# Will this change to a Trainium2 kernel pass its check?

The kernel runs 3 model parts in a row (falcon3, mt5d, qwen306) on the 8 cores of one Trainium2 chip. It is written with Tile and Bass and kept as a source tree under src/, which a build step joins into one file. The check builds it, runs it in the instruction-level simulator with the race detector on, and compares the outputs with a reference. The source before the change passes.

## The change

~~~diff
--- a/src/common/consts.py
+++ b/src/common/consts.py
@@ -20,7 +20,7 @@
         self.gap = take("gap", [128, 128], F32)
         self.ident_f, self.ident = take("ident_f", [128, 128], F32), take("ident", [128, 128], BF16)
         self.ones_f, self.ones = take("ones_f", [128, 128], F32), take("ones", [128, 128], BF16)
-        self.causal = take("causal", [128, 256], F32)
+        self.causal = take("causal", [128, 128], BF16)
         self.turn = take("turn", [128, 128], F32)
         self.pair = take("pair", [128, 16], F32)
         self.zero = take("zero", [128, 512], BF16)
@@ -65,7 +65,6 @@
         g.memset(self.ones_f[:], 1.0)
         g.memset(self.ones[:], 1.0)
         self.ones_in = line.up(g.memset(self.eps[:], EPS))
-        g.memset(self.causal[:, 0:128], 0.0)
         self.iotas = line.up(g.iota(self.key_at[:], [[1, 192]], base=0, channel_multiplier=0, allow_small_or_imprecise_dtypes=True))
         for q in range(4):
             rows = self.pair[32 * q:32 * q + 32, :]
@@ -83,7 +82,7 @@
     def make_rest(self, k):
         v = k.dve
         k.V.wait(self.iotas)
-        v.tensor_scalar(self.causal[:, 128:256], self.gap[:], 0.0, NEG, ALU.is_gt, ALU.mult)
+        v.tensor_scalar(self.causal[:], self.gap[:], 0.0, NEG, ALU.is_gt, ALU.mult)
         minus = k.V.up(v.tensor_scalar(self.turn[:], self.gap[:], -64.0, -1.0, ALU.is_equal, ALU.mult))
         k.V.wait(minus)
         v.scalar_tensor_tensor(self.turn[:], self.gap[:], 64.0, self.turn[:], ALU.is_equal, ALU.add)
--- a/src/falcon3/attention.py
+++ b/src/falcon3/attention.py
@@ -7,14 +7,14 @@
     b = k.bank[t]
     k.P.wait(p.q_in, p.k_in)
     for d in range(2):
-        mm = k.pe.matmul(b[:, 0:n], p.q[:, d, 128 * t:128 * t + 128], p.k[:, d, 0:n], start=d == 0, stop=d == 1)
+        k.pe.matmul(b[:, 0:n], p.q[:, d, 128 * t:128 * t + 128], p.k[:, d, 0:n], start=d == 0, stop=d == 1)
+    mm = k.pe.matmul(b[:, n - 128:n], c.ident[:], c.causal[:], start=False, stop=True, skip_group_check=True)
     m = p.small[:, 4 + 4 * t:5 + 4 * t]
     k.V.wait(k.P.up(mm))
-    k.V.wait(k.V.up(k.dve.tensor_tensor(p.s[t][:, 0:n], b[:, 0:n], c.causal[:, 256 - n:256], ALU.add)))
-    k.V.wait(k.V.up(k.dve.reduce_max(m, p.s[t][:, 0:n], X)))
+    k.V.wait(k.V.up(k.dve.reduce_max(m, b[:, 0:n], X)))
     k.A.wait(k.V.up(k.dve.tensor_scalar(m, m, -SCALE, None, ALU.mult)))
     r = p.small[:, 5 + 4 * t:6 + 4 * t]
-    return k.A.up(k.act.activation(p.p[t][:, 0:n], p.s[t][:, 0:n], ACT.Exp, bias=m, scale=SCALE, accum_out=r))
+    return k.A.up(k.act.activation(p.p[t][:, 0:n], b[:, 0:n], ACT.Exp, bias=m, scale=SCALE, accum_out=r))
 def weigh(k, t, exps):
     p = k.f
     n = 128 * (t + 1)
@@ -40,7 +40,7 @@
 def start(k):
     p = k.f
     p.exps = [scores(k, t) for t in range(2)]
-    k.section.uses("A", *p.s)
+    k.section.uses("P", k.c.causal)
 def first(k):
     p = k.f
     p.rows = [weigh(k, t, p.exps[t]) for t in range(2)]
--- a/src/falcon3/plan.py
+++ b/src/falcon3/plan.py
@@ -43,7 +43,6 @@
         self.ssq = W.take("f_ssq", [1, 256], F32, (F_WO, F_FFN))
         self.diag2 = W.take("f_diag2", [128, 2, 128], F32, (F_WO, F_FFN))
         T = a.region("S", 17, 4)
-        self.s = [T.take(f"f_s{t}", [128, 256], F32, (F_ATT, F_ATT)) for t in range(2)]
         self.p = [T.take(f"f_p{t}", [128, 256], BF16, (F_ATT, F_ATT)) for t in range(2)]
         self.pT = [T.take(f"f_pT{t}", [128, 2, 128], BF16, (F_ATT, F_ATT)) for t in range(2)]
         self.hid = a.region("S", 0).take("f_hid", [128, 8, 256], BF16, (F_FFN, M_QKV))
--- a/src/mt5d/attention.py
+++ b/src/mt5d/attention.py
@@ -1,6 +1,6 @@
 from src.common import softmax
 from src.common.arena import BF16
-from src.common.kernel import ALU, X
+from src.common.kernel import X
 from src.common.warm import warm
 from src.mt5d.config import SCALE
 def scores(k, g):
@@ -11,17 +11,16 @@
         h = 4 * g + i
         half = slice(64 * (h % 2), 64 * (h % 2) + 64)
         keys = p.k_all[half, :, 24 * (h // 2):24 * (h // 2) + 24]
-        mm = k.pe.matmul(b[32 * i:32 * i + 32, 0:192].rearrange("p (r n) -> p r n", r=8), p.q[half, h // 2, :], keys, start=True, stop=True)
-    return k.P.up(mm)
-def masked(k, g, full):
+        k.pe.matmul(b[32 * i:32 * i + 32, 0:192].rearrange("p (r n) -> p r n", r=8), p.q[half, h // 2, :], keys, start=True, stop=True)
+    return k.P.up(k.pe.matmul(b[:, 0:192], k.c.ident[:], p.mask[:], start=False, stop=True, skip_group_check=True))
+def exps(k, g, full):
     p = k.m
-    split = "p (r u n) -> p r u n"
+    rows = k.bank[g][:, 0:192]
+    m, r = p.small[:, 2 * g:2 * g + 1], p.small[:, 2 * g + 1:2 * g + 2]
     k.V.wait(full)
-    k.V.wait(k.V.up(k.dve.tensor_tensor(p.s[g][:].rearrange("p (u r n) -> p r u n", u=2, r=8), k.bank[g][:, 0:192].rearrange(split, r=8, u=2),
-                                        p.mask[:].rearrange(split, r=8, u=2), ALU.add)))
-    m, r = p.small[:, 2 * g:2 * g + 1], p.small[:, 2 * g + 1:2 * g + 2]
-    ready = softmax.shift(k, m, SCALE, k.V.up(k.dve.reduce_max(m, p.s[g][:], X)))
-    return softmax.exps(k, p.p[g][:], p.s[g][:], m, SCALE, r, ready)
+    ready = softmax.shift(k, m, SCALE, k.V.up(k.dve.reduce_max(m, rows, X)))
+    out = p.p[g][:].rearrange("p (u r n) -> p r u n", u=2, r=8)
+    return softmax.exps(k, out, rows.rearrange("p (r u n) -> p r u n", r=8, u=2), m, SCALE, r, ready)
 def turned(k, g, rows):
     p = k.m
     b = k.bank[3 + g].bitcast(BF16)
@@ -34,11 +33,11 @@
 def first(k):
     p = k.m
     full = [scores(k, g) for g in range(3)]
-    exps = [masked(k, g, full[g]) for g in range(3)]
-    p.rows = [softmax.divide(k, p.p[g][:], p.small[:, 2 * g + 1:2 * g + 2], exps[g]) for g in range(3)]
+    done = [exps(k, g, full[g]) for g in range(3)]
+    p.rows = [softmax.divide(k, p.p[g][:], p.small[:, 2 * g + 1:2 * g + 2], done[g]) for g in range(3)]
     warm(k, 7, 7)
-    k.section.uses("P", p.q, p.k_all)
-    k.section.uses("VA", *p.s, *p.p, p.mask, p.small, *k.bank[0:3])
+    k.section.uses("P", p.q, p.k_all, p.mask, k.c.ident)
+    k.section.uses("VA", *p.p, p.small, *k.bank[0:3])
 def second(k):
     p = k.m
     rows = p.rows
--- a/src/mt5d/plan.py
+++ b/src/mt5d/plan.py
@@ -38,12 +38,11 @@
         self.r = S.take("m_r", [128, 32], F32, live)
         self.q = S.take("m_q", [128, 6, 32], BF16, live)
         self.mix = S.take("m_mix", [128, 6, 32], BF16, live)
-        self.mask = S.take("m_mask", [128, 192], F32, live)
+        self.mask = S.take("m_mask", [128, 192], BF16, live)
         self.small = S.take("m_small", [128, 16], F32, live)
         S = a.region("S", 13, 8)
         self.k = S.take("m_k", [128, 6, 24], BF16, (M_QKV, M_SELF))
         self.v = S.take("m_v", [32, 768], BF16, (M_QKV, M_SELF))
-        self.s = [S.take(f"m_s{i}", [128, 192], F32, (M_SELF, M_SELF)) for i in range(3)]
         self.p = [S.take(f"m_p{i}", [128, 192], BF16, (M_SELF, M_SELF)) for i in range(3)]
         self.pT = [S.take(f"m_pT{i}", [96, 2, 128], BF16, (M_SELF, M_SELF)) for i in range(3)]
         S = a.region("S", 13, 8)
~~~

## Review

The change moves the masks of the falcon3 and mt5d attention into matmuls that accumulate in PSUM. Which lines of src/ name the causal tile, the mask tile, the identity tile or the section uses?

~~~text
$ grep -rnE 'causal|mask|\.ident\b|section\.uses|def uses' src
src/schedule.py:32:        k.section.uses("PVAG", *k.c.all)
src/schedule.py:79:        qkv.mask(k)
src/schedule.py:83:        k.section.uses("VA", p.small)
src/schedule.py:114:        k.section.uses("V", p.hn)
src/schedule.py:134:        k.section.uses("G", p.qpad, p.qrow, p.sum2)
src/qwen306/attention.py:16:    k.section.uses("P", p.qrow, p.k, p.qpad, p.kT)
src/qwen306/attention.py:17:    k.section.uses("V", p.s2, c.pair, n)
src/qwen306/attention.py:34:    k.pe.transpose(b[0:16, 512:640], p.p[:, 512:528], c.ident[:])
src/qwen306/attention.py:36:        full = k.pe.transpose(b[:, 128 * t:128 * t + 128], p.p[:, 128 * t:128 * t + 128], c.ident[:])
src/qwen306/attention.py:50:    k.section.uses("P", p.p, p.pT, p.v, p.v_past, p.mix, c.ident)
src/qwen306/attention.py:51:    k.section.uses("AV", p.small, k.bank[0], o, k.bank[6])
src/qwen306/ffn.py:9:    k.section.uses("P", w, src)
src/qwen306/ffn.py:10:    k.section.uses("A", b)
src/qwen306/ffn.py:17:    k.section.uses("P", parts_in, k.c.ident)
src/qwen306/ffn.py:18:    k.section.uses("VPA", p.x, out, b)
src/qwen306/ffn.py:31:    k.section.uses("P", p.gate, p.up, p.h)
src/qwen306/ffn.py:32:    k.section.uses("V", p.g, p.act, p.r, p.hid, b)
src/qwen306/ffn.py:40:            full = k.pe.transpose(b[0:16, 128 * i:128 * i + 128], p.y2T[:, 4 * h + i, :], c.ident[:])
src/qwen306/ffn.py:45:    k.section.uses("P", p.y2T, c.ident)
src/qwen306/ffn.py:46:    k.section.uses("VA", p.y2r, *(k.bank[i] for i in banks))
src/qwen306/cache.py:13:                full = k.pe.transpose(ps[:, 128 * t:128 * t + 128], p.k_rows[:, b, t, :], k.c.ident[:])
src/qwen306/cache.py:17:        k.section.uses("P", p.k_rows, k.c.ident)
src/qwen306/cache.py:18:        k.section.uses("VA", p.kT, *(k.bank[i] for i in banks))
src/qwen306/qkv.py:14:    k.section.uses("P", k.m.next_in, k.c.ident)
src/qwen306/qkv.py:15:    k.section.uses("VAG", p.x0, p.x)
src/qwen306/qkv.py:16:    k.section.uses("V", b)
src/qwen306/qkv.py:33:    k.section.uses("P", p.wq, p.wk, p.wv, p.h)
src/qwen306/qkv.py:68:    k.section.uses("P", p.usq, p.v, p.qpad, p.qrow, c.turn, c.ones_f)
src/qwen306/qkv.py:69:    k.section.uses("VA", p.u, p.ur, p.t, p.q, p.k, p.r, p.col, c.cols, c.eps, k.bank[2], k.bank[3], n, r)
src/common/products.py:12:        mm = k.pe.matmul(bank[:, 0:width], k.c.ident[:], parts(s), start=s == 0, stop=s == 7 and last is None)
src/common/products.py:14:        mm = k.pe.matmul(bank[:, 0:width], k.c.ident[:], last, start=False, stop=True)
src/common/warm.py:5:    k.section.uses("P", k.c.zero, k.bank[bank])
src/common/lines.py:34:    def uses(self, engines, *tensors):
src/common/stream.py:22:        self.k.section.uses("P", tensor)
src/common/stream.py:26:        self.k.section.uses("P", *tensors)
src/common/consts.py:21:        self.ident_f, self.ident = take("ident_f", [128, 128], F32), take("ident", [128, 128], BF16)
src/common/consts.py:23:        self.causal = take("causal", [128, 256], F32)
src/common/consts.py:33:        self.all = (self.gap, self.ident_f, self.ident, self.ones_f, self.ones, self.causal, self.turn, self.pair,
src/common/consts.py:62:        v.tensor_scalar(self.ident[:], self.gap[:], 0.0, None, ALU.is_equal)
src/common/consts.py:68:        g.memset(self.causal[:, 0:128], 0.0)
(114 lines in all)
~~~

The list showed 40 of 114 lines, with causal set in src/common/consts.py and qkv.mask(k) at src/schedule.py:79. What does src/schedule.py order, and where are the constants, the mask and the attention sections issued?

~~~text
$ cat -n src/schedule.py | sed -n '1,80p'
1	from src.common.consts import Consts
2	from src.common.exchange import Exchange
3	from src.common.kernel import Kernel
4	from src.common.lines import Section
5	from src.common.norms import Columns
6	from src.common.warm import warm
7	from src.falcon3 import attention, down, ffn, front, load, plan, reduce, wo
8	from src.mt5d import attention as m_attention, config as m_config, cross, ffn as m_ffn, load as m_load, memory, out, plan as m_plan, qkv, reduce as m_reduce
9	from src.qwen306 import attention as q_attention, cache, config as q_config, ffn as q_ffn, load as q_load, plan as q_plan, qkv as q_qkv
10	LN_EXP, SILU, GELU = "natural_log_exp_and_others", "silu_and_others", "gelu_apprx_tanh_and_others"
11	def tables(k, name):
12	    k.act.preload_act_table_set(name)
13	def falcon3(k):
14	    p = k.f
15	    with Section(k):
16	        tables(k, LN_EXP)
17	        k.rank = k.pe.partition_id()
18	        load.x(k)
19	        k.c.make(k)
20	        load.gain(k)
21	        load.turn_rows(k)
22	        k.c.load(k)
23	        k.c.load_core(k)
24	        load.qkv(k)
25	        load.wo(k)
26	        load.gate_up(k, 0)
27	        k.c.make_rest(k)
28	        front.run(k, attention.start)
29	        front.own_x(k)
30	        warm(k, 7, 2)
31	        attention.first(k)
32	        k.section.uses("PVAG", *k.c.all)
33	    attention.send(k, 0)
34	    with Section(k):
35	        attention.second(k)
36	    attention.send(k, 1)
37	    with Section(k):
38	        warm(k, 4, 14)
39	    for t in range(2):
40	        with Section(k):
41	            if t == 0:
42	                k.w.hold_sent(p.mix[1])
43	                load.gate_up(k, 1, "gate")
44	            wo.run(k, t)
45	        wo.send(k, t)
46	    with Section(k):
47	        wo.squares(k)
48	        wo.residual(k)
49	        warm(k, 4, 20)
50	    wo.send_squares(k)
51	    wo.send_residual(k)
52	    with Section(k):
53	        k.w.hold_for(p.x1_all[0])
54	        load.gate_up(k, 1, "up")
55	        ffn.start(k, 0)
56	    with Section(k):
57	        ffn.start(k, 1)
58	        k.w.depth = 6
59	        for group in (2, 3):
60	            load.gate_up(k, group)
61	        load.down(k)
62	        m_load.first(k, "kvq")
63	        m_load.memory(k)
64	        m_load.second(k)
65	        ffn.finish(k, lambda: tables(k, SILU))
66	        down.first(k)
67	        down.product(k, (4, 5))
68	    down.send(k, 0)
69	def mt5d(k):
70	    p = k.m
71	    with Section(k):
72	        down.product(k, range(6, 13))
73	        k.w.depth = 4
74	        k.w.hold(k.f.tile_in[9])
75	        m_load.third(k)
76	    with Section(k):
77	        tables(k, LN_EXP)
78	        qkv.begin(k, reduce.add_up(k, 0, 4, k.V))
79	        qkv.mask(k)
80	        down.product(k, (13,))
~~~

The list showed def uses at src/common/lines.py:34. What do the up, wait and uses calls of src/common/lines.py do with semaphores and tiles?

~~~text
$ cat -n src/common/lines.py | sed -n '1,80p'
1	class Counter:
2	    def __init__(self, k, name):
3	        self.sem, self.n, self.base = k.tc.alloc_semaphore(name), 0, 0
4	        k.counters.append(self)
5	    def up(self, ins, by=1):
6	        ins.then_inc(self.sem, by)
7	        self.n += by
8	        return self, self.n
9	class Line(Counter):
10	    def __init__(self, k, eng, name):
11	        super().__init__(k, name)
12	        self.eng, self.seen, self.name = eng, {}, name
13	    def wait(self, *marks):
14	        for m in marks:
15	            if m is None:
16	                continue
17	            who, n = m
18	            if n > who.base and n > self.seen.get(who, 0):
19	                self.eng.wait_ge(who.sem, n - who.base)
20	                self.seen[who] = n
21	class Section:
22	    def __init__(self, k):
23	        self.k, self.done, self.rest = k, {}, {}
24	    def __enter__(self):
25	        for c in self.k.counters:
26	            c.base = c.n
27	        self.body = self.k.tc.tile_critical(done=self.done)
28	        self.body.__enter__()
29	        self.k.section = self
30	        return self
31	    def finish(self, mark, *tensors):
32	        who, n = mark
33	        self.done.setdefault((who.sem, n - who.base), []).extend(t[:] for t in tensors)
34	    def uses(self, engines, *tensors):
35	        for t in tensors:
36	            self.rest.setdefault(id(t), (t, set()))[1].update(engines)
37	    def __exit__(self, *exc):
38	        if exc[0] is None:
39	            for c in self.k.counters:
40	                if c.n > c.base:
41	                    self.finish((c, c.n))
42	            for t, engines in self.rest.values():
43	                lines = [getattr(self.k, e) for e in engines]
44	                lines = [c for c in lines if c.n > c.base]
45	                assert lines, f"no engine of {engines} has a mark here: {t.name}"
46	                for c in lines:
47	                    self.finish((c, c.n), t)
48	        self.k.section = None
49	        return self.body.__exit__(*exc)
~~~

Engine V fills causal in make_rest and ident at src/common/consts.py:62, and a wait is skipped where Line.seen or the section base covers the mark. In src/falcon3/attention.py, which waits precede the score matmul, and does one cover the V write of causal and ident?

~~~text
$ cat -n src/falcon3/attention.py | sed -n '1,80p'
1	from src.common.arena import BF16
2	from src.common.kernel import ACT, ALU, X
3	from src.falcon3.config import SCALE
4	def scores(k, t):
5	    p, c = k.f, k.c
6	    n = 128 * (t + 1)
7	    b = k.bank[t]
8	    k.P.wait(p.q_in, p.k_in)
9	    for d in range(2):
10	        mm = k.pe.matmul(b[:, 0:n], p.q[:, d, 128 * t:128 * t + 128], p.k[:, d, 0:n], start=d == 0, stop=d == 1)
11	    m = p.small[:, 4 + 4 * t:5 + 4 * t]
12	    k.V.wait(k.P.up(mm))
13	    k.V.wait(k.V.up(k.dve.tensor_tensor(p.s[t][:, 0:n], b[:, 0:n], c.causal[:, 256 - n:256], ALU.add)))
14	    k.V.wait(k.V.up(k.dve.reduce_max(m, p.s[t][:, 0:n], X)))
15	    k.A.wait(k.V.up(k.dve.tensor_scalar(m, m, -SCALE, None, ALU.mult)))
16	    r = p.small[:, 5 + 4 * t:6 + 4 * t]
17	    return k.A.up(k.act.activation(p.p[t][:, 0:n], p.s[t][:, 0:n], ACT.Exp, bias=m, scale=SCALE, accum_out=r))
18	def weigh(k, t, exps):
19	    p = k.f
20	    n = 128 * (t + 1)
21	    r = p.small[:, 5 + 4 * t:6 + 4 * t]
22	    k.V.wait(exps)
23	    k.V.wait(k.V.up(k.dve.reciprocal(r, r)))
24	    return k.V.up(k.dve.tensor_scalar(p.p[t][:, 0:n], p.p[t][:, 0:n], r, None, ALU.mult))
25	def mixed(k, t, rows):
26	    p, c = k.f, k.c
27	    b = k.bank[2 + t].bitcast(BF16)
28	    k.P.wait(rows)
29	    for j in range(t + 1):
30	        full = k.pe.transpose(b[:, 128 * j:128 * j + 128], p.p[t][:, 128 * j:128 * j + 128], c.ident[:])
31	    k.V.wait(k.P.up(full))
32	    turned = k.V.up(k.dve.tensor_copy(p.pT[t][:, 0:t + 1, :], b[:, 0:128 * (t + 1)].rearrange("p (j n) -> p j n", n=128)))
33	    k.P.wait(turned, p.v_in)
34	    o = k.bank[4 + t]
35	    for d in range(2):
36	        for j in range(t + 1):
37	            mm = k.pe.matmul(o[:, 128 * d:128 * d + 128], p.v[:, j, d::2], p.pT[t][:, j, :], start=j == 0, stop=j == t)
38	    k.A.wait(k.P.up(mm))
39	    return k.A.up(k.act.copy(p.mix[t][:], o[:, 0:256]))
40	def start(k):
41	    p = k.f
42	    p.exps = [scores(k, t) for t in range(2)]
43	    k.section.uses("A", *p.s)
44	def first(k):
45	    p = k.f
46	    p.rows = [weigh(k, t, p.exps[t]) for t in range(2)]
47	    k.section.finish(mixed(k, 0, p.rows[0]), p.mix[0])
48	    k.section.uses("P", p.p[0], p.pT[0])
49	    k.section.finish(p.rows[1], p.p[1])
50	    k.section.uses("VA", *k.bank[0:3], k.bank[4], k.bank[6], k.bank[7])
51	def second(k):
52	    p = k.f
53	    k.section.finish(mixed(k, 1, p.rows[1]), p.mix[1])
54	    k.section.uses("P", p.p[1], p.pT[1], p.v, k.c.ident)
55	    k.section.uses("VA", k.bank[3], k.bank[5])
56	def send(k, t):
57	    k.x.gather(k.f.mix_all[t][:], k.f.mix[t][:], "R p f -> S p R f")
~~~

src/schedule.py:79 calls qkv.mask in the mt5d part. In src/mt5d/qkv.py, which engine writes the mask tile, in which steps and dtype, and with which marks?

~~~text
$ cat -n src/mt5d/qkv.py | sed -n '1,80p'
1	from src.common.kernel import ACT, ALU
2	from src.common.products import columns, plain
3	def begin(k, y0):
4	    p = k.m
5	    src = k.f.y0T[:, 0:6, :]
6	    p.norm.begin(src, "mt5d_g_a", y0, p.h)
7	    k.G.wait(y0)
8	    p.x_in = k.G.up(k.pool.tensor_copy(p.x[:], src))
9	    k.section.uses("AVG", k.f.y0T, p.x)
10	def mask(k):
11	    c = k.c
12	    k.dve.tensor_scalar(k.m.mask[:], c.key_at[:], c.core[:, 0:1], -1.0e30, ALU.is_gt, ALU.mult)
13	    k.section.uses("V", k.m.mask, c.key_at, c.core)
14	def factored(k, out, bank, full, factor):
15	    n = out.shape[2]
16	    k.V.wait(full, factor)
17	    b = k.bank[bank][:, 0:192].rearrange("p (i n) -> p i n", i=6)[:, :, 0:n]
18	    return k.V.up(k.dve.tensor_tensor(out, b, k.m.r[:, 0:n].unsqueeze(1).to_broadcast([128, 6, n]), ALU.mult))
19	def keys_values(k, factor):
20	    p = k.m
21	    k.P.wait(p.norm.ready, *p.w_in["wk"])
22	    keys = factored(k, p.k[:], 6, columns(k, k.bank[6], p.wk, p.h, 6, 6, 32, plain), factor)
23	    col = p.small[0:32, 15:16]
24	    for bank, lo, hi in ((7, 0, 512), (5, 512, 768)):
25	        b = k.bank[bank]
26	        k.P.wait(*p.w_in["wv"])
27	        for j in range(6):
28	            mm = k.pe.matmul(b[0:32, 0:hi - lo], p.h[:, j, :], p.wv[:, j, lo:hi], start=j == 0, stop=j == 5)
29	        full = k.P.up(mm)
30	        if bank == 7:
31	            k.V.wait(full, factor)
32	            k.V.up(k.dve.tensor_scalar(p.v[:, lo:hi], b[0:32, 0:hi - lo], col, None, ALU.mult))
33	        else:
34	            k.A.wait(full, factor)
35	            k.A.up(k.act.activation(p.v[:, lo:hi], b[0:32, 0:hi - lo], ACT.Copy, scale=col))
36	    k.section.uses("P", p.h, p.wk, p.wv)
37	    k.section.finish(keys, p.k)
38	    k.section.uses("VA", p.v, p.small, p.r, k.bank[5], k.bank[6], k.bank[7])
39	def send(k):
40	    p = k.m
41	    k.x.gather(p.k_all[:], p.k[:].rearrange("p i n -> p (i n)"), "R p f -> S p R f")
42	    for u in range(2):
43	        k.x.gather(p.v_all[u][:], p.v[12 * u:12 * u + 12, :], "R p f -> S (R p) f", block=u == 1)
44	def query(k, name, bank, factor=None, sums=None):
45	    p = k.m
46	    w = getattr(p, name)
47	    if sums is not None:
48	        factor = p.norm.factors(k.bank[sums])
49	    k.P.wait(p.norm.ready, *p.w_in[name])
50	    p.q_in = factored(k, p.q[:], bank, columns(k, k.bank[bank], w, p.h, 6, 6, 32, plain), factor)
51	    k.section.uses("P", w, p.h)
52	    k.section.uses("V", p.q, p.r, k.bank[bank])
~~~

The first 80 lines of src/schedule.py stop inside the section of qkv.mask. Which sections and marks lie between qkv.mask and the mt5d attention, and what uses does line 83 add?

~~~text
$ cat -n src/schedule.py | sed -n '76,145p'
76	    with Section(k):
77	        tables(k, LN_EXP)
78	        qkv.begin(k, reduce.add_up(k, 0, 4, k.V))
79	        qkv.mask(k)
80	        down.product(k, (13,))
81	        factor = p.norm.factors(k.bank[5], p.small[0:32, 15:16])
82	        down.product(k, (14, 15))
83	        k.section.uses("VA", p.small)
84	    with Section(k):
85	        qkv.keys_values(k, factor)
86	    qkv.send(k)
87	    with Section(k):
88	        qkv.query(k, "wq", 4, factor)
89	        memory.turn(k)
90	        warm(k, 1, 2)
91	        memory.project(k)
92	    memory.send(k)
93	    with Section(k):
94	        m_attention.first(k)
95	    with Section(k):
96	        m_attention.second(k)
97	        out.add_to_x(k, "wo", 7)
98	        p.norm.begin(p.x[:], "mt5d_g_c", p.x_in, p.h)
99	        warm(k, 2, 3)
100	        qkv.query(k, "wcq", 1, sums=0)
101	        k.G.wait(p.q_in)
102	    down.send(k, 1)
103	    memory.tail(k)
104	    with Section(k):
105	        q_load.keys(k, 0, 8)
106	        q_load.front(k)
107	        q_load.values(k, 0, 1)
108	        cross.first(k)
109	    with Section(k):
110	        cross.second(k)
111	        out.add_to_x(k, "wco", 1)
112	        p.norm.begin(p.x[:], "mt5d_g_m", p.x_in)
113	        p.norm.scaled(k.bank[2], p.hn[:], (3, 3))
114	        k.section.uses("V", p.hn)
115	    k.x.gather(p.h_all[:], p.hn[:].rearrange("p i n -> p (i n)"), "R p f -> S p R f")
116	    with Section(k):
117	        tables(k, GELU)
118	        reduce.add_up(k, 1, 4, k.A)
119	    with Section(k):
120	        k.w.hold_for(p.h_all)
121	        q_load.values(k, 1, 5)
122	        m_ffn.run(k)
123	    m_ffn.send(k)
124	def qwen306(k):
125	    p = k.q
126	    with Section(k):
127	        tables(k, LN_EXP)
128	        k.pool.memset(p.qrow[:], 0.0)
129	        k.pool.memset(p.sum2[:], 0.0)
130	        p.zeroed = k.G.up(k.pool.memset(p.qpad[:], 0.0))
131	        warm(k, 5, 2)
132	        k.turner.run(k, 16, (0, 1, 2, 3, 7))
133	        reduce.rows(k, (4, 6))
134	        k.section.uses("G", p.qpad, p.qrow, p.sum2)
135	    reduce.send(k)
136	    with Section(k):
137	        k.w.hold_sent(k.m.next)
138	        q_load.values(k, 5, 8)
139	        q_load.rest(k)
140	        q_qkv.take_x(k, 4)
141	        warm(k, 7, 4)
142	        q_qkv.turn(k, *q_qkv.project(k, 5))
143	        warm(k, 7, 5)
144	        full, s2 = q_attention.scores(k)
145	        done = q_attention.rows(k, full, s2)
~~~

The change edits scores and masked in src/mt5d/attention.py. What does the whole file hold before the change, which waits stand ahead of the score matmuls, and who reads the P tile afterwards?

~~~text
$ cat -n src/mt5d/attention.py | sed -n '1,80p'
1	from src.common import softmax
2	from src.common.arena import BF16
3	from src.common.kernel import ALU, X
4	from src.common.warm import warm
5	from src.mt5d.config import SCALE
6	def scores(k, g):
7	    p = k.m
8	    b = k.bank[g]
9	    k.P.wait(p.q_in)
10	    for i in range(4):
11	        h = 4 * g + i
12	        half = slice(64 * (h % 2), 64 * (h % 2) + 64)
13	        keys = p.k_all[half, :, 24 * (h // 2):24 * (h // 2) + 24]
14	        mm = k.pe.matmul(b[32 * i:32 * i + 32, 0:192].rearrange("p (r n) -> p r n", r=8), p.q[half, h // 2, :], keys, start=True, stop=True)
15	    return k.P.up(mm)
16	def masked(k, g, full):
17	    p = k.m
18	    split = "p (r u n) -> p r u n"
19	    k.V.wait(full)
20	    k.V.wait(k.V.up(k.dve.tensor_tensor(p.s[g][:].rearrange("p (u r n) -> p r u n", u=2, r=8), k.bank[g][:, 0:192].rearrange(split, r=8, u=2),
21	                                        p.mask[:].rearrange(split, r=8, u=2), ALU.add)))
22	    m, r = p.small[:, 2 * g:2 * g + 1], p.small[:, 2 * g + 1:2 * g + 2]
23	    ready = softmax.shift(k, m, SCALE, k.V.up(k.dve.reduce_max(m, p.s[g][:], X)))
24	    return softmax.exps(k, p.p[g][:], p.s[g][:], m, SCALE, r, ready)
25	def turned(k, g, rows):
26	    p = k.m
27	    b = k.bank[3 + g].bitcast(BF16)
28	    k.P.wait(rows)
29	    for u in range(2):
30	        full = k.pe.transpose(b[0:96, 128 * u:128 * u + 128], p.p[g][:, 96 * u:96 * u + 96], k.c.ident[:])
31	    line, copy = (k.V, k.dve.tensor_copy) if g == 1 else (k.A, k.act.copy)
32	    line.wait(k.P.up(full))
33	    return line.up(copy(p.pT[g][:], b[0:96, 0:256].rearrange("p (u n) -> p u n", u=2)))
34	def first(k):
35	    p = k.m
36	    full = [scores(k, g) for g in range(3)]
37	    exps = [masked(k, g, full[g]) for g in range(3)]
38	    p.rows = [softmax.divide(k, p.p[g][:], p.small[:, 2 * g + 1:2 * g + 2], exps[g]) for g in range(3)]
39	    warm(k, 7, 7)
40	    k.section.uses("P", p.q, p.k_all)
41	    k.section.uses("VA", *p.s, *p.p, p.mask, p.small, *k.bank[0:3])
42	def second(k):
43	    p = k.m
44	    rows = p.rows
45	    turns = [turned(k, g, rows[g]) for g in range(3)]
46	    b = k.bank[6]
47	    for h in range(12):
48	        g, i = h // 4, h % 4
49	        k.P.wait(turns[g])
50	        out = b[64 * (h % 2):64 * (h % 2) + 64, 32 * (h // 2):32 * (h // 2) + 32]
51	        for u in range(2):
52	            mm = k.pe.matmul(out, p.v_all[u][:, 64 * h:64 * h + 64], p.pT[g][:, u, 32 * i:32 * i + 32], start=u == 0, stop=u == 1, skip_group_check=True)
53	    k.V.wait(k.P.up(mm))
54	    p.mix_in = k.V.up(k.dve.tensor_copy(p.mix[:], b[:, 0:192].rearrange("p (i n) -> p i n", i=6)))
55	    k.section.uses("P", *p.v_all, *p.p, *p.pT, p.mix, k.c.ident)
56	    k.section.uses("VA", *k.bank[3:7])
~~~

second in src/mt5d/attention.py reads the P tile by transpose at line 30, and scores waits p.q_in. The reads gave src/falcon3/attention.py:8 and src/mt5d/attention.py:9 as the waits ahead of the score matmuls. Open hazards: order of V writes of causal and mask against P reads, start flags in a shared bank, four-dimensional Exp views. What do the docs pages say of start, stop, accumulation and zero regions in PSUM?

~~~text
$ grep -rnE 'skip_group_check|zero.?region|pending|accumulat|start=|accum_out' docs
(library or docs, not printed)
~~~

src/schedule.py:28 passes attention.start to front.run, after make_rest at line 27. In src/falcon3/front.py, where is that callback issued, which line makes q_in and k_in, and what writes banks 0 and 1 after the callback?

~~~text
$ cat -n src/falcon3/front.py | sed -n '77,140p'
77	def turn(k, bank, out, full):
78	    p = k.f
79	    b = k.bank[bank][:].rearrange("p (h n) -> p h n", h=2)
80	    k.V.wait(full, p.turn_ready)
81	    k.dve.tensor_tensor(p.t1[:], b, p.cos[:].unsqueeze(1).to_broadcast([128, 2, 256]), ALU.mult)
82	    both = k.V.up(k.dve.tensor_tensor(p.t2[:], b, p.sin[:].unsqueeze(1).to_broadcast([128, 2, 256]), ALU.mult))
83	    k.V.wait(both)
84	    k.dve.tensor_tensor(out[:, 0, :], p.t1[:, 0, :], p.t2[:, 1, :], ALU.subtract)
85	    done = k.V.up(k.dve.tensor_tensor(out[:, 1, :], p.t1[:, 1, :], p.t2[:, 0, :], ALU.add))
86	    k.V.wait(done)
87	    return done
88	def run(k, between):
89	    p = k.f
90	    warm(k, 7, 5)
91	    transpose_x(k)
92	    token_factors(k)
93	    project(k, "q", 4, 0)
94	    project(k, "k", 5, 0)
95	    q = project(k, "q", 4, 1)
96	    turn_tables(k)
97	    k.c.turn_cols(k, k.bank[0], p.xT_in[0])
98	    kk = project(k, "k", 5, 1)
99	    p.q_in = turn(k, 4, p.q, q)
100	    p.k_in = turn(k, 5, p.k, kk)
101	    project_v(k, 0)
102	    between(k)
103	    k.A.wait(project_v(k, 1))
104	    for t in range(2):
105	        v = k.act.activation(p.v[:, t, :], k.bank[6][:, 256 * t:256 * t + 256], ACT.Copy, scale=p.small[:, t:t + 1])
106	    p.v_in = k.A.up(v)
107	    s = k.section
108	    s.finish(p.k_in, k.bank[5])
109	    s.finish(p.v_in, p.v)
110	    s.uses("P", p.x_rows, p.xT, p.wq, p.wk, p.wv, p.diag, p.cos_rows, p.sin_rows, p.q, p.k)
111	    s.uses("VA", p.x_rows, p.small, p.rbc, p.t1, p.t2, p.cos, p.sin, p.junk)
~~~

Line 102 of src/falcon3/front.py issues the scores after q_in and k_in, which are V marks behind make_rest, and project_v uses bank 6. src/common/lines.py:27 opens tile_critical with the done marks, and the change gives the Exp of mt5d views of three free dimensions. What do docs/ state on tile_critical and on the dimension limits of access patterns?

~~~text
$ grep -rnE 'tile_critical|free dim|[345]D (AP|access|pattern)|dims? max|at most [345] (dim|free)' docs
(library or docs, not printed)
~~~

The hit for limits, line 12 of the ScalarE page, gave sizes, not a count of dimensions. Line 154 of the page of advanced engine details says that on TRN2 first_mm clears has_written bits, not data, in the bank of dst on the quadrants written, and line 126 of the PSUM page concerns the scope of start. How does the PSUM page treat quadrants, order and mixed tile shapes?

~~~text
$ cat -n docs/trainium-docs/memories/02-psum.md | sed -n '95,174p'
(library or docs, not printed)
~~~

The hits at lines 118 and 140 of the Tile page describe critical sections and done. What waits does a section get for the tensors its body touches, and what must done list?

~~~text
$ cat -n docs/trainium-docs/programming-models/02-tile.md | sed -n '112,190p'
(library or docs, not printed)
~~~

Line 127 of the PSUM page clears by quadrants, so four starts in separate quadrants keep each other, and 02-tile.md:153 says that, for a section with done=, Tile holds a body's instruction back until previous work on its tensors is done. Full-height after half-height matmuls stay unanswered. What does the check of the changed kernel report?

## Verdict

1. The change adds the masks by identity matmuls into PSUM; V and A now read the score banks directly.
2. Causal: make_rest (consts.py:86) writes it on V before front.run. P waits for q_in and k_in (attention.py:8), later V marks. Old columns 256-n:256 put the mask on the last 128 keys, as the new slice does.
3. mt5d mask: V writes it in the section of schedule.py:76-83 and qkv.py:13 lists it; the mask matmul stands in the later section of schedule.py:93, which has done=, so Tile makes it wait for that earlier write (02-tile.md:153).
4. Start flags: on TRN2 a start=True matmul clears the has_written bits of its bank, not the data, and only in the 32-partition quadrants it writes. The four starts at 32*i therefore keep each other, and the mask matmul adds to all four.
5. Bank order: P mark, V reduce_max, V shift, then A Exp. Old uses "VA" lines cover banks 0 to 2; after the scores, project_v in front.py uses bank 6, warm at schedule.py:30 bank 7, and mixed(k, 0) in first banks 2 and 4.
6. Open: full-height matmuls behind half-height ones in one bank, likely harmless. The three-dimensional Exp output is likely accepted. Likely the kernel passes.

Forecast: passes.

## The check

~~~text
tile_stack_falcon3_mt5d_qwen306.py: 41 modules, 1739 lines
Relative error of output 0 in the simulator: 4.502e-03
Relative error of output 1 in the simulator: 7.207e-03
Relative error of output 2 in the simulator: 7.350e-03
1 passed
~~~

## What the pass rests on

The changed kernel passed with relative errors 4.502e-03, 7.207e-03 and 7.350e-03, without showing which order carries it. The readers of the score banks are now V and A, with one P mark behind the mask matmul. Does the check still pass when the mark sits on the last score matmul instead?

The P mark behind the causal matmul in src/falcon3/attention.py is what V waits for before reduce_max, and A follows V. It guards the bank against being read before the mask is added. With the mark moved one matmul earlier, to the second score product, the wait no longer covers the causal matmul, so a P write and a V read of the same bank and quadrants have nothing that orders them. The race detector should name that pair.

~~~diff
--- a/src/falcon3/attention.py
+++ b/src/falcon3/attention.py
@@ -7,8 +7,8 @@
     b = k.bank[t]
     k.P.wait(p.q_in, p.k_in)
     for d in range(2):
-        k.pe.matmul(b[:, 0:n], p.q[:, d, 128 * t:128 * t + 128], p.k[:, d, 0:n], start=d == 0, stop=d == 1)
-    mm = k.pe.matmul(b[:, n - 128:n], c.ident[:], c.causal[:], start=False, stop=True, skip_group_check=True)
+        mm = k.pe.matmul(b[:, 0:n], p.q[:, d, 128 * t:128 * t + 128], p.k[:, d, 0:n], start=d == 0, stop=d == 1)
+    k.pe.matmul(b[:, n - 128:n], c.ident[:], c.causal[:], start=False, stop=True, skip_group_check=True)
     m = p.small[:, 4 + 4 * t:5 + 4 * t]
     k.V.wait(k.P.up(mm))
     k.V.wait(k.V.up(k.dve.reduce_max(m, b[:, 0:n], X)))
~~~

Data race: the race detector should stop the run on bank 0 or bank 1, between the causal matmul on P and reduce_max on V in src/falcon3/attention.py.

~~~text
tile_stack_falcon3_mt5d_qwen306.py: 41 modules, 1739 lines
E   concourse.bass_interp.WorkerRaceCondition: Worker process crashed during simulation: 1 (exit code 1), 2 (exit code 1), 3 (exit code 1), 4 (exit code 1), 5 (exit code 1), 6 (exit code 1), 7 (exit code 1), 8 (exit code 1)
E   Worker 1 raised bass_rust.PsumBankConflict: PSUM bank conflict (core 0): DVE READ(bank0) and the earlier PE WRITE(bank0) both use PSUM bank 0, partitions 0-31, and nothing orders them: the earlier instruction is PE instruction #130 and engine DVE is only synchronized with PE instructions through #129. Two engines may not access one 2048-byte PSUM bank within the same 32-partition quadrant at the same time, reads included and whether or not their bytes overlap (here partitions 0-127 on PE and 0-127 on DVE): the bank is one single-ported RAM per partition and the hardware does not arbitrate. On trn2 the NEFF runs to completion and NRT reports TRAINIUM_NC_ERROR_TYPE_PSUM_COLLISION (NRT_EXEC_COMPLETED_WITH_ERR, code 1004), a colliding read can return corrupted data and a colliding Activation or DVE write is mostly dropped; measured for every pairing of a PE write, an Activation read or write and a DVE read or write in one block, clean across quadrants and across banks. Order the two with a semaphore wait, or put them on different banks. (neuron-cc's scheduler fences such pairs, in a 
E   Prior Instruction I-564 :  PE Matmult out=[dt.float32@bank0_set:[[512, 128], [1, 128]]] in=[dt.bfloat16@timed_kernel/c_causal_99_set:[[128, 128], [1, 128]], dt.bfloat16@timed_kernel/c_ident_96_set:[[128, 128], [1, 128]]] start_tensor_calc=False stop_tensor_calc=True tile_size=(128, 128) tile_position=(0, 0)  layer=timed_kernel
E   Current Instruction I-566 : DVE TensorReduce wait:S[pe]>=19 out=[dt.float32@timed_kernel/f_small_141_set+4:[[16, 128], [1, 1]]] in=[dt.float32@bank0_set:[[512, 128], [1, 128]]] op=AluOpType.max axis=AxisListType.X  update:S[dve]++1 layer=timed_kernel
E   Prior WRITE AP: PhysicalAccessPattern(ap=[[512, 128], [1, 128]], offset=0, dtype=dt.float32, dynamic_ap_info=None, memref='bank0', memsetref='bank0_set', shape_register=None, bass_ap=None)
E   Current READ AP: PhysicalAccessPattern(ap=[[512, 128], [1, 128]], offset=0, dtype=dt.float32, dynamic_ap_info=None, memref='bank0', memsetref='bank0_set', shape_register=None, bass_ap=None)
E   Prior Instruction Traceback:
E     File "test_sim_stack_falcon3_mt5d_qwen306.py", line 1161, in test_tile_stack_falcon3_mt5d_qwen306
E       _rtest()
E     File "test_sim_stack_falcon3_mt5d_qwen306.py", line 867, in test_tile_stack_falcon3_mt5d_qwen306
E       _ret = tile_stack_falcon3_mt5d_qwen306_kernel(tc, ins, outs)
E     File "src/main.py:6, in tile_stack_falcon3_mt5d_qwen306_kernel
E       schedule__run(tc, ins, outs)
E     File "src/schedule.py:184, in schedule__run
E       schedule__falcon3(k)
E     File "src/schedule.py:28, in schedule__falcon3
E       falcon3_front__run(k, falcon3_attention__start)
E     File "src/falcon3/front.py:102, in falcon3_front__run
E       between(k)
E     File "src/falcon3/attention.py:42, in falcon3_attention__start
E       p.exps = [falcon3_attention__scores(k, t) for t in range(2)]
E     File "src/falcon3/attention.py:11, in falcon3_attention__scores
E       k.pe.matmul(b[:, n - 128:n], c.ident[:], c.causal[:], start=False, stop=True, skip_group_check=True)
E   Current Instruction Traceback:
E     File "test_sim_stack_falcon3_mt5d_qwen306.py", line 1161, in test_tile_stack_falcon3_mt5d_qwen306
E       _rtest()
E     File "test_sim_stack_falcon3_mt5d_qwen306.py", line 867, in test_tile_stack_falcon3_mt5d_qwen306
E       _ret = tile_stack_falcon3_mt5d_qwen306_kernel(tc, ins, outs)
E     File "src/main.py:6, in tile_stack_falcon3_mt5d_qwen306_kernel
E       schedule__run(tc, ins, outs)
E     File "src/schedule.py:184, in schedule__run
E       schedule__falcon3(k)
E     File "src/schedule.py:28, in schedule__falcon3
E       falcon3_front__run(k, falcon3_attention__start)
E     File "src/falcon3/front.py:102, in falcon3_front__run
E       between(k)
E     File "src/falcon3/attention.py:42, in falcon3_attention__start
E       p.exps = [falcon3_attention__scores(k, t) for t in range(2)]
E     File "src/falcon3/attention.py:14, in falcon3_attention__scores
E       k.V.wait(k.V.up(k.dve.reduce_max(m, b[:, 0:n], common_kernel__X)))
E   (The other workers' errors are in this exception's `raised`, and on stderr.)
1 failed
~~~

## Why

In scores of src/falcon3/attention.py as changed, the P mark sits on the causal matmul, the last of the three matmuls into the score bank there; V waits for it before reduce_max, and A waits for V's mark on the scaled maximum before Exp reads the same bank. The changed kernel passed. With the mark moved to the second score matmul, the run failed with PsumBankConflict, reported under WorkerRaceCondition: PE instruction #130, the causal matmul, wrote bank0, while DVE was synchronized with PE only through #129. The runs do not isolate the mt5d mask matmul, the wait for q_in and k_in that precedes the read of causal, or the dropped score tiles.

In falcon3's scores, both passing versions marked the last matmul into the bank before V read it, and the version that marked one matmul earlier failed.

Read before the verdict: src/schedule.py:1-80, src/common/lines.py:1-80, src/falcon3/attention.py:1-80, src/mt5d/qkv.py:1-80, src/schedule.py:76-145, src/mt5d/attention.py:1-80, src/falcon3/front.py:77-140, docs/trainium-docs/memories/02-psum.md:95-174, docs/trainium-docs/programming-models/02-tile.md:112-190.
